# Will this change to a Trainium2 kernel pass its check?

The kernel runs 3 model parts in a row (fastc, vitl, phimoe) on the 8 cores of one Trainium2 chip. It is written with Tile and Bass and kept as a source tree under src/, which a build step joins into one file. The check builds it, runs it in the instruction-level simulator with the race detector on, and compares the outputs with a reference. The source before the change passes.

## The change

~~~diff
--- a/src/common/memory.py
+++ b/src/common/memory.py
@@ -80,7 +80,8 @@
     "vl_c": (2048, "enter", "enter"),
     "vl_rinv": (209536, "enter", "vattend"),
     "vl_up2": (12288, "enter", "enter"),
-    "vl_b_up": (12544, "enter", "mlp"),
+    "ph_gb_rows": (27648, "enter", "keys"),
+    "vl_b_up": (12544, "enter", "pattend"),
     "vl_PT0": (2048, "vattend", "vattend"),
     "vl_PT1": (6144, "vattend", "vattend"),
     "vl_mix_send": (18432, "vattend", "project"),
@@ -88,6 +89,8 @@
     "vl_xr": (24576, "enter", "project"),
     "vl_b_down": (35840, "vattend", "project"),
     "ph_cols": (210752, "keys", "pattend"),
+    "ph_gb": (210784, "keys", "pattend"),
+    "ph_own_rows": (211904, "keys", "leave"),
     "ident32": (210944, "keys", "pattend"),
     "ph_mask": (211456, "keys", "pattend"),
     "ph_tiles16": (211520, "keys", "keys"),
@@ -113,6 +116,7 @@
     "ph_last_hid": (60928, "mlp", "mlp"),
     "ph_share": (12800, "mlp", "pattend"),
     "ph_shares": (22528, "mlp", "pattend"),
+    "ph_y1T": (29184, "pattend", "leave"),
     "vl_y10": (10240, "pattend", "leave"),
     "ph_xT": (15680, "pattend", "pattend"),
     "ph_c": (15936, "pattend", "pattend"),
@@ -122,7 +126,6 @@
     "ph_cn": (16768, "pattend", "pattend"),
     "ph_scaled": (17280, "pattend", "pattend"),
     "ph_hT": (18304, "pattend", "pattend"),
-    "ph_res": (18816, "pattend", "leave"),
     "ph_raw": (18944, "pattend", "pattend"),
     "ph_qk": (19104, "pattend", "pattend"),
     "ph_vT": (19264, "pattend", "pattend"),
@@ -142,7 +145,7 @@
     "vl_y14": (12032, "leave", "leave"),
     "ph_mixT": (13376, "leave", "leave"),
     "ph_y2": (14400, "leave", "leave"),
-    "ph_y2_all": (27648, "leave", "leave"),
+    "ph_y2_all": (22528, "leave", "leave"),
 }
 def verify(sizes):
     index = STAGES.index
--- a/src/phimoe/attend.py
+++ b/src/phimoe/attend.py
@@ -65,7 +65,7 @@
         made = mix(m, h, own, Pn, v_new)
         done.at(m.pe.now(), m.const.ident, h.shares, h.avg, h.ones, h.diag, h.xT, h.sq, h.hT, h.wq, h.wk, h.wv, h.rot, h.raw, h.qk, h.keys, h.sT, h.ident32,
                 h.Pn, h.vT, h.v_new, h.PT, h.PT_new, h.values, m.arena.pairs[3])
-        done.at(made, h.xT, h.c, h.sq, h.res, h.root, h.diag, h.ident32, h.cn, h.cols.cols, h.scaled, h.hT, h.raw, h.qk, h.sT, h.s_new, h.mask, h.stats,
+        done.at(made, h.xT, h.c, h.sq, h.y1T, h.root, h.diag, h.ident32, h.cn, h.gb, h.scaled, h.hT, h.raw, h.qk, h.sT, h.s_new, h.mask, h.stats,
                 h.P, h.Pn, h.PT, h.PT_new, h.mix, m.arena.pairs[3])
         done.act = [h.vT, h.v_new, h.P, h.s_new, h.stats, m.const.half, m.arena.pairs[3]]
         done.pool = [h.root, m.const.half]
--- a/src/phimoe/leave.py
+++ b/src/phimoe/leave.py
@@ -11,13 +11,13 @@
     nc, pe, act = m.nc, m.pe, m.act
     ps = m.arena.bank(6)[0:ROWS, 0:256]
     with section(m, "ph_leave") as done:
-        for j in range(2):
-            nc.tensor.matmul(ps[:, 128 * j : 128 * j + 128], lhsT=h.res[:, j, :], rhs=m.const.ident[:, :], start=j == 0, stop=False)
+        for k in range(8):
+            nc.tensor.matmul(ps[:, k:256:8], lhsT=h.y1T[:, k, :], rhs=h.own_rows[:, :], start=k == 0, stop=False)
         for k in range(16):
             t = nc.tensor.matmul(ps, lhsT=h.mixT[:, k, :], rhs=h.wo[:, k, :], start=False, stop=k == 15)
         act.wait(pe.did(t))
         act.did(nc.scalar.copy(out=h.y2[:, :], in_=ps))
-        done.pe = [h.res, h.mixT, h.wo, m.const.ident, m.arena.pairs[3]]
+        done.pe = [h.y1T, h.own_rows, h.mixT, h.wo, m.arena.pairs[3]]
         done.act = [h.y2, m.arena.pairs[3]]
 def mix_to_all(h):
     return to_all(h.mix_all[:, :, :], h.mix[:, :], "R p f -> S p R f")
--- a/src/phimoe/prepare.py
+++ b/src/phimoe/prepare.py
@@ -12,13 +12,19 @@
         dve.did(g.memset(h.ones[:, :], 1.0))
         for j in range(4):
             self.tiles = dve.did(g.tensor_copy(out=h.tiles16[:, j, :], in_=c.ident[0:OWN, 0:OWN]))
+        dve.did(g.tensor_copy(out=h.own_rows[:, :], in_=c.ident[:, m.ds((m.pid_dve & 3) * 32, 32)]))
+        ps = m.arena.bank16(4)[:, 64:96].rearrange("p (k r) -> p k r", r=4)
+        for k in range(8):
+            last = nc.tensor.transpose(ps[:, k, :], h.gb_rows[:, k:1024:8], c.ident[0:4, 0:4])
+        dve.wait(m.pe.did(last))
+        self.gb = dve.did(g.tensor_copy(out=h.gb[:, :, :], in_=ps))
         dve.wait(h.cols.turn(m, 5))
         dve.wait(dve.did(g.tensor_scalar(h.rot[:, :], c.ident[:, :], cos, None, ALU.mult)))
         dve.did(g.tensor_scalar(h.rot[0:64, 64:128], c.ident[0:64, 0:64], sin[0:64, :], None, ALU.mult))
         dve.did(g.tensor_scalar(h.rot[64:128, 0:64], c.minus[64:128, 64:128], sin[64:128, :], None, ALU.mult))
     def mask(self, m, h):
         nc, pe, dve, ps = m.nc, m.pe, m.dve, m.arena.bank(4)[0:64, 0:OWN]
-        pe.wait(self.tiles)
+        pe.wait(self.tiles, self.gb)
         dve.wait(pe.did(nc.tensor.matmul(ps, lhsT=h.tiles16[:, :, :].rearrange("b h c -> b (h c)"), rhs=m.const.ident[0:OWN, 0:OWN], start=True, stop=True)))
         dve.did(nc.vector.tensor_scalar(h.mask[:, :], ps, 1.0, 1e30, ALU.subtract, ALU.mult))
 def turn_keys(m, h, blocks):
@@ -36,7 +42,7 @@
 def prepare(m, h):
     with section(m, "ph_prepare") as done:
         Constants(m, h).mask(m, h)
-        done.pe = [h.cols.rows, h.tiles16, m.const.ident, m.arena.pairs[2]]
-        done.dve = [h.ones, h.cols.cols, h.mask, h.rot, h.tiles16, m.const.ident, m.const.minus, m.arena.pairs[2]]
+        done.pe = [h.cols.rows, h.gb_rows, h.tiles16, m.const.ident, m.arena.pairs[2]]
+        done.dve = [h.ones, h.gb, h.own_rows, h.cols.cols, h.mask, h.rot, h.tiles16, m.const.ident, m.const.minus, m.arena.pairs[2]]
         done.pool = [h.ident32, h.avg, h.root, m.const.ident]
 
--- a/src/phimoe/rows.py
+++ b/src/phimoe/rows.py
@@ -21,7 +21,7 @@
     by_row = lambda x: x.unsqueeze(1).to_broadcast(one)
     dve.wait(dve.did(nc.vector.tensor_tensor(h.c[:, :, :], h.xT[:, :, :], by_row(mean), ALU.subtract)))
     squares = dve.did(nc.vector.tensor_tensor(h.sq[:, :, :], h.c[:, :, :], h.c[:, :, :], ALU.mult))
-    dve.did(nc.vector.tensor_copy(out=h.res[:, :, :], in_=y1[:, m.ds((m.pid_dve & 3) * 2, 2), :]))
+    dve.did(nc.vector.tensor_copy(out=h.y1T[:, :, :], in_=y1))
     own.up(2)
     var = m.arena.bank(7)[0:OWN, 32:33]
     pe.wait(squares)
@@ -37,7 +37,7 @@
     pe.wait(diag)
     dve.wait(pe.did(nc.tensor.matmul(roots, lhsT=h.ones[:, :], rhs=h.diag[:, :], start=True, stop=True)))
     dve.wait(dve.did(nc.vector.tensor_tensor(h.cn[:, :, :], h.c[:, :, :], by_row(roots), ALU.mult)))
-    gain, bias = (h.cols.cols[:, 16 * j : 16 * j + 16].rearrange("p (c k) -> p c k", c=2).unsqueeze(3).to_broadcast(wide) for j in range(2))
+    gain, bias = (h.gb[:, :, 2 * j : 2 * j + 2].rearrange("p k c -> p c k").unsqueeze(3).to_broadcast(wide) for j in range(2))
     dve.wait(dve.did(nc.vector.tensor_tensor(h.scaled[:, :, :, :], h.cn[:, :, :].unsqueeze(1).to_broadcast(wide), gain, ALU.mult)))
     t = dve.did(nc.vector.tensor_tensor(h.hT[:, :, :, :], h.scaled[:, :, :, :], bias, ALU.add))
     own.down(42)
--- a/src/phimoe/state.py
+++ b/src/phimoe/state.py
@@ -7,7 +7,9 @@
 class Phimoe:
     def __init__(self, m, stream):
         at, i = m.arena.at, m.ins
-        self.cols = Columns(m, "ph", [(k, i["phimoe_" + k]) for k in ("g_a", "b_a")], spare=2)
+        self.cols = Columns(m, "ph", [], spare=2)
+        self.gb_rows, self.gb = at("ph_gb_rows", [4, 1024], BF16), at("ph_gb", [128, 8, 4], F32)
+        self.own_rows = at("ph_own_rows", [128, 32], BF16)
         self.ident32 = at("ident32", [128, 128], F32)
         self.mask = at("ph_mask", [64, OWN], F32)
         self.tiles16 = at("ph_tiles16", [OWN, 4, OWN], BF16)
@@ -30,7 +32,7 @@
         self.diag = at("ph_diag", [OWN, OWN], F32)
         self.ones = at("ph_ones", [OWN, 128], F32)
         self.cn = at("ph_cn", [128, 8, OWN], F32)
-        self.res = at("ph_res", [128, 2, ROWS], BF16)
+        self.y1T = at("ph_y1T", [128, 8, ROWS], BF16)
         self.scaled = at("ph_scaled", [128, 2, 8, OWN], F32)
         self.hT = at("ph_hT", [128, 2, 8, OWN], BF16)
         self.raw = at("ph_raw", [128, 5, OWN], BF16)
@@ -49,13 +51,20 @@
         self.mixT = at("ph_mixT", [128, 16, ROWS], BF16)
         self.y2 = at("ph_y2", [ROWS, 256], BF16)
         self.y2_all = at("ph_y2_all", [ROWS, 2048], BF16)
-        self.wq = stream.add_at("ph_wq", 16, RING_AT + 7 * SLOT, i["phimoe_w_q"])
-        self.wk, self.wv, self.wo = (stream.add_at("ph_w" + c, s, RING_AT + b, i["phimoe_w_" + c], "kv") for c, s, b in (("k", 17, 0), ("v", 17, 4096), ("o", 18, 8192)))
+        self.wq, self.wk, self.wv = (self.weight(m, stream, k, s, b, i["phimoe_w_" + k]) for k, s, b in (("q", 16, 7 * SLOT), ("k", 17, 0), ("v", 17, 4096)))
+        self.wo = stream.add_at("ph_wo", 18, RING_AT + 8192, i["phimoe_w_o"])
+    @staticmethod
+    def weight(m, stream, k, slot, inner, src):
+        t = m.arena.on("ph_w" + k, [128, 16, src.shape[1]], BF16, RING_AT + inner)
+        stream.load("ph_w" + k, slot, t, [(t[:, :, :].rearrange("p (c k) n -> p c (k n)", c=2), src.rearrange("(c p k) n -> p c (k n)", p=128, k=8))], "q" if k == "q" else "kv")
+        return t
     def load_small(self, batch, m):
         q, i, r = m.nc.sync, m.ins, self.cols.n - 2
         table = m.nc.inline_tensor(m.np.array([[r == 7] for r in range(8)], dtype="float32"), name="ph_last_core")
         batch.load(q, self.flag, (self.flag[:, :], table[m.ds(m.pid, 1), :].to_broadcast([128, 1])))
         self.cols.load(batch, q, [(self.cols.rows[r + j : r + j + 1, c : c + 64], i[k]) for j, k in enumerate(("phimoe_cos", "phimoe_sin")) for c in (0, 64)])
+    def load_late(self, batch, q, ins):
+        batch.load(q, self.gb_rows, *[(self.gb_rows[2 * j : 2 * j + 2, :], ins["phimoe_" + k].rearrange("(c n) -> c n", c=2)) for j, k in enumerate(("g_a", "b_a"))])
     def load(self, m, done):
         for t, k in ((self.keys, "phimoe_k_past"), (self.values, "phimoe_v_past")):
             batch = Batch(m, done, k)
--- a/src/schedule.py
+++ b/src/schedule.py
@@ -57,7 +57,7 @@
     with opened(m, outs, 2, "aside") as cc:
         cc.point_to_point(m, plan, outs)
     stream.start(7, 13, 14)
-    v.load_late(m)
+    v.load_late(m, h)
     with opened(m, [v.mix_got[:, :, :]], 1) as cc:
         vl_attend.attend(m, v)
         cc.send(vl_attend.to_owners(v))
--- a/src/vitl/last.py
+++ b/src/vitl/last.py
@@ -17,7 +17,7 @@
         done.at(pe.now(), h.last_got, v.up[0])
         x = m.arena.bank(7)[:, 0:256]
         for k in range(8):
-            last = nc.tensor.transpose(x[:, ROWS * k : ROWS * k + ROWS], v.xb[rows, 128 * k : 128 * k + 128], h.ident32[rows, rows])
+            last = nc.tensor.transpose(x[:, ROWS * k : ROWS * k + ROWS], v.xb[rows, k:1024:8], h.ident32[rows, rows])
         dve.wait(pe.did(last))
         kept = dve.did(nc.vector.tensor_scalar(h.last_x[:, :], x, h.flag[:, 0:1], None, ALU.mult))
         own.up(1)
@@ -25,7 +25,7 @@
         share = m.arena.bank(6)[:, 128:384]
         for k in range(8):
             for j in range(4):
-                last = nc.tensor.matmul(share[:, ROWS * k : ROWS * k + ROWS], lhsT=v.down[0][:, j, 128 * k : 128 * k + 128], rhs=h.last_hid[:, j, :], start=j == 0, stop=j == 3)
+                last = nc.tensor.matmul(share[:, ROWS * k : ROWS * k + ROWS], lhsT=v.down[0][:, j, k:1024:8], rhs=h.last_hid[:, j, :], start=j == 0, stop=j == 3)
         dve.wait(pe.did(last), kept)
         made = dve.did(nc.vector.scalar_tensor_tensor(h.share[:, :], share, 1 / SLOPE, h.last_x[:, :], ALU.mult, ALU.add))
         done.at(pe.now(), v.xb, h.ident32, v.down[0], h.last_hid, m.arena.pairs[3])
--- a/src/vitl/state.py
+++ b/src/vitl/state.py
@@ -53,11 +53,12 @@
         rows = lambda k, h: ins[f"vitl_{k}_a"][512 * h : 512 * h + 512].rearrange("(p k) -> p k", k=4)
         batch.load(q, self.gb16, *[(self.gb16[:, j, 4 * h : 4 * h + 4], rows(k, h)) for j, k in enumerate("gb") for h in range(2)])
         batch.load(q, self.bv, (self.bv[:, :], ins["vitl_b_v"].unsqueeze(0)))
-    def load_late(self, m):
+    def load_late(self, m, h):
         q, i = m.nc.sync, m.ins
         with section(m, "vl_load_late") as done:
             batch = Batch(m, done, "late")
             batch.load(q, self.b_o, (self.b_o[0:1, :], i["vitl_b_o"].unsqueeze(0)))
             batch.load(q, self.b_down, (self.b_down[:, :], i["vitl_b_down"].unsqueeze(0).to_broadcast([128, 1024])))
+            h.load_late(batch, q, i)
             batch.end()
 
~~~

## Review

This read of src/common/memory.py is to show the offsets and stages. Which tiles lie on the bytes of ph_gb_rows in the same stages?

~~~text
$ cat -n src/common/memory.py | sed -n '1,80p'
1	STAGES = ("start", "ffn1", "heads", "attend", "conv", "ffn2", "out",
2	          "enter", "vattend", "keys", "project", "mlp",
3	          "pattend", "leave")
4	SLAB = 212_000
5	RING_AT, SLOT, RING = 61_440, 16_384, 8
6	FIXED_AT = RING_AT + RING * SLOT
7	PLAN = {
8	    "ident": (0, "start", "leave"),
9	    "minus": (256, "start", "keys"),
10	    "pick": (512, "start", "project"),
11	    "half": (1856, "start", "pattend"),
12	    "fc_early_rows": (2048, "start", "ffn1"),
13	    "fc_up_rows_f1": (6144, "start", "ffn1"),
14	    "fc_up_rows_f2": (7168, "start", "ffn1"),
15	    "fc_taps_rows": (3072, "start", "heads"),
16	    "fc_rows": (2432, "start", "heads"),
17	    "fc_bias_rows": (4096, "start", "ffn2"),
18	    "fc_angles": (9216, "start", "ffn1"),
19	    "fc_mix_got": (16000, "start", "conv"),
20	    "fc_n_stats": (18048, "start", "out"),
21	    "fc_n_mv": (18112, "start", "out"),
22	    "fc_n_rstd": (18144, "start", "out"),
23	    "fc_n_xn0": (18176, "start", "out"),
24	    "fc_n_xn1": (19200, "start", "out"),
25	    "fc_mask": (32704, "start", "conv"),
26	    "fc_xin0": (32768, "start", "ffn1"),
27	    "fc_xin1": (33792, "start", "ffn1"),
28	    "fc_rinv": (60896, "start", "attend"),
29	    "tops": (210976, "start", "vattend"),
30	    "fc_early_cols": (2304, "ffn1", "ffn1"),
31	    "fc_b_ups_f1": (2880, "ffn1", "ffn1"),
32	    "fc_b_ups_f2": (2944, "ffn1", "ffn2"),
33	    "fc_cols": (2688, "ffn1", "ffn2"),
34	    "fc_taps_cols": (3328, "ffn1", "heads"),
35	    "fc_trig": (8192, "ffn1", "ffn1"),
36	    "fc_x": (9856, "ffn1", "out"),
37	    "fc_hT": (20224, "ffn1", "ffn2"),
38	    "fc_diag": (21568, "ffn1", "conv"),
39	    "fc_trigT": (30784, "ffn1", "heads"),
40	    "fc_rot": (31424, "ffn1", "heads"),
41	    "fc_hid": (34816, "ffn1", "ffn1", "ffn2", "ffn2"),
42	    "fc_wqk": (40960, "ffn1", "heads"),
43	    "fc_qT": (53760, "ffn1", "attend"),
44	    "fc_kT": (56352, "ffn1", "attend"),
45	    "fc_V": (58912, "ffn1", "attend"),
46	    "fc_raw": (13952, "heads", "heads"),
47	    "fc_straight": (35328, "heads", "heads"),
48	    "fc_turned": (36608, "heads", "heads"),
49	    "fc_qk": (49152, "heads", "attend"),
50	    "fc_v0": (51712, "heads", "attend"),
51	    "fc_v1": (52736, "heads", "attend"),
52	    "fc_mix_send": (13952, "attend", "conv"),
53	    "fc_PT0": (32768, "attend", "attend"),
54	    "fc_PT1": (36224, "attend", "attend"),
55	    "fc_rest": (60256, "attend", "attend"),
56	    "fc_part": (60768, "attend", "attend"),
57	    "fc_bc_g_out": (6144, "conv", "out"),
58	    "fc_bc_b_out": (7168, "conv", "out"),
59	    "fc_gate": (32768, "conv", "conv"),
60	    "fc_u": (35456, "conv", "conv"),
61	    "vl_c_all0": (51200, "conv", "enter"),
62	    "vl_c_all1": (56320, "conv", "enter"),
63	    "vl_rows": (208896, "conv", "ffn2"),
64	    "vl_bv": (209984, "conv", "out"),
65	    "vl_gb16": (209408, "conv", "out"),
66	    "ph_rows": (210496, "conv", "keys"),
67	    "ph_flag": (209440, "conv", "mlp"),
68	    "vl_V": (13952, "ffn2", "vattend"),
69	    "vl_b_o": (25600, "ffn2", "project"),
70	    "fc_y00": (40960, "ffn2", "vattend"),
71	    "vl_qT": (43008, "ffn2", "vattend"),
72	    "vl_kT": (47104, "ffn2", "vattend"),
73	    "vl_cols": (209152, "ffn2", "project"),
74	    "vl_gain": (209920, "ffn2", "ffn2"),
75	    "vl_bv2": (210240, "ffn2", "enter"),
76	    "fc_cT0": (16064, "out", "enter"),
77	    "fc_cT1": (16704, "out", "enter"),
78	    "fc_y01": (41984, "out", "vattend"),
79	    "vl_bias": (209952, "out", "enter"),
80	    "vl_c": (2048, "enter", "enter"),
~~~

This read is to show the second part of the table and the verify function. Does verify reject tiles that overlap in both bytes and stages?

~~~text
$ cat -n src/common/memory.py | sed -n '81,154p'
81	    "vl_rinv": (209536, "enter", "vattend"),
82	    "vl_up2": (12288, "enter", "enter"),
83	    "vl_b_up": (12544, "enter", "mlp"),
84	    "vl_PT0": (2048, "vattend", "vattend"),
85	    "vl_PT1": (6144, "vattend", "vattend"),
86	    "vl_mix_send": (18432, "vattend", "project"),
87	    "vl_mix_got": (20480, "vattend", "mlp"),
88	    "vl_xr": (24576, "enter", "project"),
89	    "vl_b_down": (35840, "vattend", "project"),
90	    "ph_cols": (210752, "keys", "pattend"),
91	    "ident32": (210944, "keys", "pattend"),
92	    "ph_mask": (211456, "keys", "pattend"),
93	    "ph_tiles16": (211520, "keys", "keys"),
94	    "ph_rot": (211648, "keys", "pattend"),
95	    "ph_avg": (14912, "keys", "pattend"),
96	    "ph_ones": (15168, "keys", "pattend"),
97	    "vl_mixT": (22528, "project", "project"),
98	    "vl_xb": (31744, "project", "leave"),
99	    "vl_n_stats": (37888, "project", "project"),
100	    "vl_n_mv": (27648, "project", "project"),
101	    "vl_n_rstd": (27680, "project", "project"),
102	    "vl_shift": (27712, "project", "project"),
103	    "vl_n_xn0": (38016, "project", "project"),
104	    "vl_hT": (40096, "project", "pattend"),
105	    "ph_last_send": (59392, "project", "mlp"),
106	    "vl_down3": (43008, "keys", "leave"),
107	    "ph_last_got": (28672, "project", "mlp"),
108	    "vl_hid0": (2048, "mlp", "leave"),
109	    "vl_hid1": (4096, "mlp", "leave"),
110	    "vl_hid2": (6144, "mlp", "leave"),
111	    "vl_hid3": (8192, "mlp", "leave"),
112	    "ph_last_x": (59904, "mlp", "mlp"),
113	    "ph_last_hid": (60928, "mlp", "mlp"),
114	    "ph_share": (12800, "mlp", "pattend"),
115	    "ph_shares": (22528, "mlp", "pattend"),
116	    "vl_y10": (10240, "pattend", "leave"),
117	    "ph_xT": (15680, "pattend", "pattend"),
118	    "ph_c": (15936, "pattend", "pattend"),
119	    "ph_sq": (16448, "pattend", "pattend"),
120	    "ph_diag": (16704, "pattend", "pattend"),
121	    "ph_root": (13312, "keys", "pattend"),
122	    "ph_cn": (16768, "pattend", "pattend"),
123	    "ph_scaled": (17280, "pattend", "pattend"),
124	    "ph_hT": (18304, "pattend", "pattend"),
125	    "ph_res": (18816, "pattend", "leave"),
126	    "ph_raw": (18944, "pattend", "pattend"),
127	    "ph_qk": (19104, "pattend", "pattend"),
128	    "ph_vT": (19264, "pattend", "pattend"),
129	    "ph_v_new": (19296, "pattend", "pattend"),
130	    "ph_sT": (19552, "pattend", "pattend"),
131	    "ph_s_new": (20064, "pattend", "pattend"),
132	    "ph_P": (20128, "pattend", "pattend"),
133	    "ph_Pn": (21216, "pattend", "pattend"),
134	    "ph_PT": (21760, "pattend", "pattend"),
135	    "ph_PT_new": (22016, "pattend", "pattend"),
136	    "ph_stats": (22144, "pattend", "pattend"),
137	    "ph_mix": (22176, "pattend", "leave"),
138	    "ph_mix_all": (26624, "pattend", "leave"),
139	    "vl_y11": (10752, "pattend", "leave"),
140	    "vl_y12": (11264, "leave", "leave"),
141	    "vl_y13": (11776, "leave", "leave"),
142	    "vl_y14": (12032, "leave", "leave"),
143	    "ph_mixT": (13376, "leave", "leave"),
144	    "ph_y2": (14400, "leave", "leave"),
145	    "ph_y2_all": (27648, "leave", "leave"),
146	}
147	def verify(sizes):
148	    index = STAGES.index
149	    spans = [(name, at, at + sizes[name], index(held[i]), index(held[i + 1])) for name, (at, *held) in PLAN.items() for i in range(0, len(held), 2)]
150	    for i, (name, lo, hi, first, last) in enumerate(spans):
151	        assert hi <= RING_AT or lo >= FIXED_AT + SLOT and hi <= SLAB, name
152	        for other, lo2, hi2, first2, last2 in spans[i + 1 :]:
153	            apart = hi <= lo2 or hi2 <= lo or last < first2 or last2 < first
154	            assert apart, f"{name} and {other} want the same bytes at the same time"
~~~

This read of src/schedule.py is to show the order of the parts and where the late load and the phimoe preparation stand. Between which opened groups does load_late run?

~~~text
$ cat -n src/schedule.py | sed -n '1,80p'
1	from src.common.exchange import in_written_order, on_core_0, opened
2	from src.common.names import BF16, SP
3	from src.common.stream import Stream
4	from src.fastc import attend as fc_attend
5	from src.fastc.conv import conv
6	from src.fastc.config import EPS
7	from src.fastc.ffn import ffn, then_norm
8	from src.fastc.final import rows_plan, second_group, store_rows, then_out, to_next, turn_out
9	from src.fastc.qkv import queries_keys, to_heads, values, values_to_heads
10	from src.fastc.start import Meanwhile, load_small, other_diagonals, start
11	from src.fastc.state import Fastc
12	from src.phimoe import attend as ph_attend
13	from src.phimoe.leave import collect, leave, mix_to_all, y2_of_all
14	from src.phimoe.prepare import prepare, turn_keys
15	from src.phimoe.rows import shares_to_all
16	from src.phimoe.state import Phimoe
17	from src.vitl import attend as vl_attend
18	from src.vitl.config import PIECES
19	from src.vitl.enter import enter
20	from src.vitl.fold import Fold, fold_bias_now
21	from src.vitl.last import last_mlp
22	from src.vitl.mlp import Own, rest
23	from src.vitl.project import last_to_all, project, turn_bias
24	from src.vitl.state import Vitl
25	def fastc(m, f, v, h, stream):
26	    start(m, f, stream)
27	    ffn(m, f, f.xin, "f1", f.f1up, f.f1down, Meanwhile(m, f), then_norm(m, f, EPS), 3)
28	    with opened(m, [f.qT[0:64, :], f.kT[0:64, :]], 2) as cc:
29	        queries_keys(m, f)
30	        cc.send(*to_heads(f))
31	    with opened(m, [f.V[:, :, 0:64]], 3, "values") as cc:
32	        values(m, f)
33	        cc.send(*values_to_heads(f))
34	    other_diagonals(m, f)
35	    stream.start(3, 4, 5, 6, behind=(f.kT, f.V))
36	    with opened(m, [f.mix_got[0:84, :, :]], 1) as cc:
37	        fc_attend.attend(m, f)
38	        cc.send(fc_attend.to_owners(f))
39	    stream.start(8, 9, behind=(f.mix_got,))
40	    load_small(m, f, v, h)
41	    with opened(m, [c[:, :, :, :] for c in v.c_all], 2) as cc:
42	        conv(m, f)
43	        stream.start(10, 11)
44	        ffn(m, f, f.x, "f2", f.f2up, f.f2down, Fold(m, v), then_out(m, f), 5)
45	        turn_out(m, f, 0)
46	        cc.send(to_next(f, v, 0))
47	        second_group(m, f)
48	        fold_bias_now(m, v)
49	        turn_keys(m, h, (0, 1))
50	        turn_out(m, f, 1)
51	        cc.send(to_next(f, v, 1))
52	def vitl(m, f, v, h, stream, y0_all):
53	    turn_bias(m, v)
54	    enter(m, v)
55	    stream.start(12, behind=v.c_all)
56	    plan, outs = rows_plan(f, v, y0_all)
57	    with opened(m, outs, 2, "aside") as cc:
58	        cc.point_to_point(m, plan, outs)
59	    stream.start(7, 13, 14)
60	    v.load_late(m)
61	    with opened(m, [v.mix_got[:, :, :]], 1) as cc:
62	        vl_attend.attend(m, v)
63	        cc.send(vl_attend.to_owners(v))
64	    store_rows(m, f, y0_all)
65	    prepare(m, h)
66	    turn_keys(m, h, (2, 3))
67	    stream.start(15, behind=(v.mix_got,))
68	    own = Own(m, v)
69	    with opened(m, [h.last_got[:, :, :]], 1, "last") as cc:
70	        project(m, v, h)
71	        last_to_all(m, h, cc)
72	    with opened(m, [h.shares[:, :, :]], 1) as cc:
73	        last_mlp(m, v, h, own)
74	        cc.send(shares_to_all(h))
75	    stream.start(16, 17, 18, behind=(h.shares,))
76	    return own
77	def phimoe(m, v, h, own):
78	    store = m.nc.sync.dma_start
79	    rows = m.outs[1][:, :].rearrange("(r p) f -> p r f", p=128)
80	    def y1_out(i):
~~~

This read of src/phimoe/prepare.py is to show the Constants class before the change. Which engine runs each instruction and what does each wait for?

~~~text
$ cat -n src/phimoe/prepare.py | sed -n '1,41p'
1	from src.common.engines import section
2	from src.common.names import ALU
3	from src.phimoe.config import OWN
4	class Constants:
5	    def __init__(self, m, h):
6	        nc, dve, pool, c = m.nc, m.dve, m.pool, m.const
7	        g, r = nc.vector, h.cols.n - 2
8	        cos, sin = h.cols.cols[:, r : r + 1], h.cols.cols[:, r + 1 : r + 2]
9	        pool.did(nc.gpsimd.tensor_copy(out=h.ident32[:, :], in_=c.ident[:, :]))
10	        for t, value in ((h.avg, 1 / 1024), (h.root, 1.0)):
11	            pool.did(nc.gpsimd.memset(t[:, :], value))
12	        dve.did(g.memset(h.ones[:, :], 1.0))
13	        for j in range(4):
14	            self.tiles = dve.did(g.tensor_copy(out=h.tiles16[:, j, :], in_=c.ident[0:OWN, 0:OWN]))
15	        dve.wait(h.cols.turn(m, 5))
16	        dve.wait(dve.did(g.tensor_scalar(h.rot[:, :], c.ident[:, :], cos, None, ALU.mult)))
17	        dve.did(g.tensor_scalar(h.rot[0:64, 64:128], c.ident[0:64, 0:64], sin[0:64, :], None, ALU.mult))
18	        dve.did(g.tensor_scalar(h.rot[64:128, 0:64], c.minus[64:128, 64:128], sin[64:128, :], None, ALU.mult))
19	    def mask(self, m, h):
20	        nc, pe, dve, ps = m.nc, m.pe, m.dve, m.arena.bank(4)[0:64, 0:OWN]
21	        pe.wait(self.tiles)
22	        dve.wait(pe.did(nc.tensor.matmul(ps, lhsT=h.tiles16[:, :, :].rearrange("b h c -> b (h c)"), rhs=m.const.ident[0:OWN, 0:OWN], start=True, stop=True)))
23	        dve.did(nc.vector.tensor_scalar(h.mask[:, :], ps, 1.0, 1e30, ALU.subtract, ALU.mult))
24	def turn_keys(m, h, blocks):
25	    nc, pe, act = m.nc, m.pe, m.act
26	    with section(m, "ph_keys") as done:
27	        for j in blocks:
28	            b = j % 2
29	            ps = m.arena.bank16(b)
30	            for n in range(8):
31	                t = nc.tensor.transpose(ps[:, n * 128 : n * 128 + 128], h.keys[:, 4 * j + n // 2, n % 2, :], m.const.ident[:, :])
32	            act.wait(pe.did(t))
33	            t = act.did(nc.scalar.copy(out=h.keys[:, 4 * j : 4 * j + 4, :, :].rearrange("p b t k -> p (b t k)"), in_=ps))
34	            done.at(t, h.keys, m.arena.pairs[0])
35	        done.pe = [h.keys, m.const.ident, m.arena.pairs[0]]
36	def prepare(m, h):
37	    with section(m, "ph_prepare") as done:
38	        Constants(m, h).mask(m, h)
39	        done.pe = [h.cols.rows, h.tiles16, m.const.ident, m.arena.pairs[2]]
40	        done.dve = [h.ones, h.cols.cols, h.mask, h.rot, h.tiles16, m.const.ident, m.const.minus, m.arena.pairs[2]]
41	        done.pool = [h.ident32, h.avg, h.root, m.const.ident]
~~~

ph_gb_rows spans the bytes 27648 to 29696 (4 rows of 1024 BF16) and ends in keys, while ph_last_got at 28672 starts in project. Verify rejects tiles that overlap in both bytes and stages. load_late stands between two opened groups. Hazards: reuse of bytes, lost waits on DMA, PSUM bank 4, feature order, b_up, strided start flag. How does section report its tiles?

~~~text
$ cat -n src/common/engines.py | sed -n '1,51p'
1	from contextlib import contextmanager
2	class Line:
3	    def __init__(self, sem, engine):
4	        self.engine, self.sem, self.n, self.seen = engine, sem, 0, {}
5	    def did(self, ins):
6	        ins.then_inc(self.sem, 1)
7	        self.n += 1
8	        return self, self.n
9	    def wait(self, *ticks):
10	        for tick in ticks:
11	            if tick is None:
12	                continue
13	            line, n = tick
14	            if self.seen.get(line, 0) < n:
15	                self.engine.wait_ge(line.sem, n)
16	                self.seen[line] = n
17	    def now(self):
18	        return self, self.n
19	class Done:
20	    def __init__(self):
21	        self.pe, self.act, self.dve, self.pool, self.more = [], [], [], [], {}
22	    def at(self, tick, *tensors):
23	        line, n = tick
24	        self.more.setdefault((line.sem, n), []).extend(tensors)
25	@contextmanager
26	def section(m, name):
27	    lines = {"pe": m.pe, "act": m.act, "dve": m.dve, "pool": m.pool}
28	    for line in lines.values():
29	        line.n, line.seen = 0, {}
30	    done, table = Done(), {}
31	    with m.tc.tile_critical(name=name, done=table):
32	        yield done
33	        for key, line in lines.items():
34	            tensors = getattr(done, key)
35	            assert line.n > 0 or not tensors, (name, key)
36	            if line.n:
37	                table.setdefault((line.sem, line.n), []).extend(whole(t) for t in tensors)
38	        for key, tensors in done.more.items():
39	            table.setdefault(key, []).extend(whole(t) for t in tensors)
40	def whole(t):
41	    return t[(slice(None),) * len(t.shape)]
42	class Banks:
43	    def __init__(self, m, banks):
44	        self.m, self.banks, self.turn, self.free = m, banks, 0, {}
45	    def take(self):
46	        b = self.banks[self.turn % len(self.banks)]
47	        self.turn += 1
48	        self.m.pe.wait(self.free.get(b))
49	        return b
50	    def give(self, b, tick):
51	        self.free[b] = tick
~~~

The schedule showed last_got and shares as targets of opened exchanges. This read is to show src/common/exchange.py. How is the target that other cores write into passed to the collective?

~~~text
$ cat -n src/common/exchange.py | sed -n '1,62p'
1	from contextlib import contextmanager
2	from concourse import mybir
3	from concourse.replica_groups import get_cc_xor_peer_info
4	from src.common.names import EVERYONE
5	class Opened:
6	    def __init__(self, cc):
7	        self.cc, self.sems = cc, iter(cc.sems)
8	    def send(self, *moves):
9	        for out, src, kind, pattern, sizes in moves:
10	            sem = next(self.sems)
11	            inc = self.cc.remote_dma_broadcast_einops(out, src, remote_sem=sem, sizes=sizes, exact_deps=True, **{kind: pattern})
12	            self.cc.wait_inc(sem, inc, acquire=[out])
13	    def gather(self, m, *moves):
14	        sems = [next(self.sems) for _ in moves]
15	        for arm in m.tc.SwitchCoreId([mybir.EngineType.Pool], n=128):
16	            rank = arm.logical % 8
17	            if not rank:
18	                self.cc.wait_entry_barrier(synchronizes=[out for out, _ in moves])
19	            for sem, (out, src) in zip(sems, moves):
20	                if rank:
21	                    self.cc.remote_dma(out[:, rank, :], src, remote_sem=sem, **route(arm, 0))
22	                else:
23	                    inc = sum(route(arm, r)["dma_engine_mask"].bit_count() for r in range(1, 8))
24	                    self.cc.wait_inc(sem, inc, acquire=[out])
25	    def point_to_point(self, m, plan, outs):
26	        sems = [next(self.sems) for _ in outs]
27	        for arm in m.tc.SwitchCoreId([mybir.EngineType.Pool], n=128):
28	            rank = arm.logical % 8
29	            for to, n, out, src in plan[rank]:
30	                self.cc.remote_dma(out, src, remote_sem=sems[n], **route(arm, to))
31	            if not plan[rank]:
32	                self.cc.wait_entry_barrier(synchronizes=outs)
33	            for n, out in enumerate(outs):
34	                inc = sum(route(arm, r)["dma_engine_mask"].bit_count() for r in range(8) for to, k, *_ in plan[r] if (to, k) == (rank, n))
35	                if inc:
36	                    self.cc.wait_inc(sems[n], inc, acquire=[out])
37	    def from_core(self, m, rank, out, src):
38	        sem = next(self.sems)
39	        for arm in m.tc.SwitchCoreId([mybir.EngineType.Pool], n=128):
40	            if arm.logical % 8 == rank:
41	                for r in (0, 1, 2, 3, 4, 5, 6, 7):
42	                    self.cc.remote_dma(out, src, remote_sem=sem, **route(arm, r))
43	            else:
44	                self.cc.wait_entry_barrier(synchronizes=[out])
45	            self.cc.wait_inc(sem, route(arm, rank)["dma_engine_mask"].bit_count(), acquire=[out])
46	@contextmanager
47	def opened(m, outs, sends, stream=None):
48	    with m.tc.collective(replica_groups=EVERYONE, shared_outs=outs, sems=sends, stream=stream) as cc:
49	        yield Opened(cc)
50	def route(arm, rank):
51	    to = get_cc_xor_peer_info(arm.logical, arm.logical % 8 ^ rank)
52	    return dict(pid=to.peer_pid, routing_id=to.peer_routing_id, dma_engine_mask=to.peer_dma_mask)
53	def on_core_0(m, engine):
54	    for arm in m.tc.SwitchCoreId([engine], n=128):
55	        if arm.logical % 8 == 0:
56	            yield
57	def in_written_order(m):
58	    return m.tc.manual_schedule(engines={mybir.EngineType.Pool, mybir.EngineType.SP})
59	def to_all(out, src, pattern, **sizes):
60	    return out, src, "repeat", pattern, sizes or None
61	def swap(out, src, pattern, **sizes):
62	    return out, src, "rearrange", pattern, sizes or None
~~~

The first part of the schedule ended inside the phimoe function. This read is to show the rest. In which order do attend, leave and the exchange of y2_all run?

~~~text
$ cat -n src/schedule.py | sed -n '77,109p'
77	def phimoe(m, v, h, own):
78	    store = m.nc.sync.dma_start
79	    rows = m.outs[1][:, :].rearrange("(r p) f -> p r f", p=128)
80	    def y1_out(i):
81	        cols = slice(PIECES[i][0], PIECES[i][0] + PIECES[i][1])
82	        store(out=rows[:, 0, cols], in_=v.y1[i][:, :])
83	        store(out=rows[:, 1:8, cols], in_=h.y1_all[i][:, 1:8, :])
84	    y1 = [(h.y1_all[i][:, :, :], v.y1[i][:, :]) for i in range(len(PIECES))]
85	    with opened(m, [out for out, _ in y1[:2]], 2, "aside") as cc:
86	        ph_attend.attend(m, h, own)
87	        cc.gather(m, *y1[:2])
88	    with opened(m, [h.mix_all[:, :, :]], 1) as cc:
89	        cc.send(mix_to_all(h))
90	    with opened(m, [*(out for out, _ in y1[2:]), h.y2_all[:, :]], len(PIECES) - 1, "aside") as cc:
91	        rest(m, v, own, 32 - own.k)
92	        cc.gather(m, y1[2])
93	        collect(m, h)
94	        rest(m, v, own, 64)
95	        leave(m, h)
96	        cc.gather(m, *y1[3:], (y2_of_all(h), h.y2[:, :]))
97	    for _ in on_core_0(m, SP):
98	        for i in range(len(PIECES)):
99	            y1_out(i)
100	        store(out=m.outs[2][:, 0:256], in_=h.y2[:, :])
101	        store(out=m.outs[2][:, 256:2048], in_=h.y2_all[:, 256:2048])
102	def run(m):
103	    y0_all = m.nc.dram_tensor("y0_all", [1280, 512], BF16)
104	    stream = Stream(m)
105	    f, v, h = Fastc(m, stream), Vitl(m, stream), Phimoe(m, stream)
106	    m.arena.check()
107	    with in_written_order(m):
108	        fastc(m, f, v, h, stream)
109	        phimoe(m, v, h, vitl(m, f, v, h, stream, y0_all))
~~~

The diff shows only parts of src/phimoe/rows.py. This read is to show the file whole. What shape does y1 have?

~~~text
$ cat -n src/phimoe/rows.py | sed -n '1,44p'
1	from src.common.exchange import to_all
2	from src.common.names import ALU
3	from src.phimoe.config import EPS, OWN, ROWS
4	def shares_to_all(h):
5	    return to_all(h.shares[:, :, :], h.share[:, :], "R p f -> S p R f")
6	def rows(m, h, own):
7	    nc, pe, dve, pool = m.nc, m.pe, m.dve, m.pool
8	    half, wide, one = m.pid_dve & 1, [128, 2, 8, OWN], [128, 8, OWN]
9	    y1 = m.arena.bank(6)[:, 0:256]
10	    for r in range(8):
11	        last = nc.tensor.matmul(y1, lhsT=m.const.ident[:, :], rhs=h.shares[:, r, :], start=r == 0, stop=r == 7)
12	    y1 = y1.rearrange("p (k t) -> p k t", t=ROWS)
13	    dve.wait(pe.did(last))
14	    t = dve.did(nc.vector.tensor_copy(out=h.xT[:, :, :], in_=y1[:, :, m.ds(half * OWN, OWN)]))
15	    own.up(1)
16	    mean = m.arena.bank(7)[:, 0:OWN]
17	    pe.wait(t)
18	    for k in range(8):
19	        last = nc.tensor.matmul(mean, lhsT=h.avg[:, :], rhs=h.xT[:, k, :], start=k == 0, stop=k == 7)
20	    dve.wait(pe.did(last))
21	    by_row = lambda x: x.unsqueeze(1).to_broadcast(one)
22	    dve.wait(dve.did(nc.vector.tensor_tensor(h.c[:, :, :], h.xT[:, :, :], by_row(mean), ALU.subtract)))
23	    squares = dve.did(nc.vector.tensor_tensor(h.sq[:, :, :], h.c[:, :, :], h.c[:, :, :], ALU.mult))
24	    dve.did(nc.vector.tensor_copy(out=h.res[:, :, :], in_=y1[:, m.ds((m.pid_dve & 3) * 2, 2), :]))
25	    own.up(2)
26	    var = m.arena.bank(7)[0:OWN, 32:33]
27	    pe.wait(squares)
28	    for k in range(8):
29	        last = nc.tensor.matmul(var, lhsT=h.sq[:, k, :], rhs=h.avg[:, 0:1], start=k == 0, stop=k == 7)
30	    dve.wait(pe.did(last))
31	    pool.wait(dve.did(nc.vector.tensor_scalar(h.root[0:OWN, 0:1], var, EPS, None, ALU.add)))
32	    dve.wait(pool.did(nc.gpsimd.tensor_tensor(h.root[:, 1:2], h.root[:, 0:1], m.const.half[:, 0:1], ALU.pow)))
33	    diag = dve.did(nc.vector.tensor_scalar(h.diag[:, :], h.ident32[0:OWN, 0:OWN], h.root[0:OWN, 1:2], None, ALU.mult))
34	    own.up(1)
35	    own.down(6)
36	    roots = m.arena.bank(7)[:, 64 : 64 + OWN]
37	    pe.wait(diag)
38	    dve.wait(pe.did(nc.tensor.matmul(roots, lhsT=h.ones[:, :], rhs=h.diag[:, :], start=True, stop=True)))
39	    dve.wait(dve.did(nc.vector.tensor_tensor(h.cn[:, :, :], h.c[:, :, :], by_row(roots), ALU.mult)))
40	    gain, bias = (h.cols.cols[:, 16 * j : 16 * j + 16].rearrange("p (c k) -> p c k", c=2).unsqueeze(3).to_broadcast(wide) for j in range(2))
41	    dve.wait(dve.did(nc.vector.tensor_tensor(h.scaled[:, :, :, :], h.cn[:, :, :].unsqueeze(1).to_broadcast(wide), gain, ALU.mult)))
42	    t = dve.did(nc.vector.tensor_tensor(h.hT[:, :, :, :], h.scaled[:, :, :, :], bias, ALU.add))
43	    own.down(42)
44	    return t
~~~

The diff shows only one hunk of src/phimoe/attend.py. This read is to show the file. Which tiles does the section report, and is shares among them?

~~~text
$ cat -n src/phimoe/attend.py | sed -n '1,72p'
1	from src.common.engines import section
2	from src.common.names import ACT, ALU, AXIS_X
3	from src.phimoe.config import OWN, SCALE
4	from src.phimoe.qkv import qkv
5	from src.phimoe.rows import rows
6	def scores(m, h, own, qk, v_new):
7	    nc, pe, dve = m.nc, m.pe, m.dve
8	    q = h.qk[:, 0:4, :]
9	    pe.wait(qk)
10	    ps = m.arena.bank(6)[0:64, 128 : 128 + OWN]
11	    new = pe.did(nc.tensor.matmul(ps, lhsT=q.rearrange("p h b -> p (h b)"), rhs=h.qk[:, 4, :], start=True, stop=True))
12	    pe.wait(v_new)
13	    by_key = m.arena.bank(7)[:, 128:256].rearrange("p (t h b) -> p t h b", t=2, b=OWN)
14	    for b in range(OWN):
15	        for t in range(2):
16	            last = nc.tensor.matmul(by_key[:, t, :, b], lhsT=h.keys[:, b, t, :], rhs=q[:, :, b], start=True, stop=True)
17	    dve.wait(new)
18	    s_new = dve.did(nc.vector.tensor_tensor(h.s_new[:, :], ps, h.mask[:, :], ALU.add))
19	    dve.wait(pe.did(last))
20	    sT = dve.did(nc.vector.tensor_copy(out=h.sT[:, :, :], in_=by_key.rearrange("p t h b -> p t (h b)")))
21	    own.down(4)
22	    pe.wait(sT)
23	    for t in range(2):
24	        last = nc.tensor.transpose(m.arena.bank(6)[0:64, 256 + t * 128 : 384 + t * 128], h.sT[:, t, :], h.ident32[:, :])
25	    return pe.did(last), s_new
26	def softmax(m, h, rows, s_new):
27	    nc, act, dve, st = m.nc, m.act, m.dve, h.stats
28	    past = m.arena.bank(6)[0:64, 256:512]
29	    dve.wait(s_new)
30	    dve.did(nc.vector.tensor_reduce(out=st[:, 1:2], in_=h.s_new[:, :], axis=AXIS_X, op=ALU.max))
31	    dve.wait(rows)
32	    dve.wait(dve.did(nc.vector.tensor_reduce(out=st[:, 0:1], in_=past, axis=AXIS_X, op=ALU.max)))
33	    act.wait(dve.did(nc.vector.tensor_scalar(st[:, 2:3], st[:, 0:1], st[:, 1:2], -SCALE, ALU.max, ALU.mult)))
34	    act.did(nc.scalar.activation(out=h.P[:, 0:256], in_=past, func=ACT.Exp, scale=SCALE, bias=st[:, 2:3], accum_out=st[:, 3:4]))
35	    t = act.did(nc.scalar.activation(out=h.P[:, 256:272], in_=h.s_new[:, :], func=ACT.Exp, scale=SCALE, bias=st[:, 2:3], accum_out=st[:, 4:5]))
36	    dve.wait(t)
37	    dve.wait(dve.did(nc.vector.tensor_tensor(st[:, 5:6], st[:, 3:4], st[:, 4:5], ALU.add)))
38	    dve.wait(dve.did(nc.vector.reciprocal(st[:, 6:7], st[:, 5:6])))
39	    return dve.did(nc.vector.tensor_scalar(h.Pn[:, :], h.P[:, :], st[:, 6:7], None, ALU.mult))
40	def mix(m, h, own, Pn, v_new):
41	    nc, pe, act, dve = m.nc, m.pe, m.act, m.dve
42	    ps = m.arena.bank16(7)[:, 512:704]
43	    pe.wait(Pn, v_new)
44	    for t in range(2):
45	        nc.tensor.transpose(ps[:, t * 64 : t * 64 + 64], h.Pn[:, t * 128 : t * 128 + 128], m.const.ident[0:64, 0:64])
46	    dve.wait(pe.did(nc.tensor.transpose(ps[0:OWN, 128:192], h.Pn[:, 256:272], m.const.ident[0:64, 0:64])))
47	    dve.did(nc.vector.tensor_copy(out=h.PT_new[:, :], in_=ps[0:OWN, 128:192]))
48	    t = dve.did(nc.vector.tensor_copy(out=h.PT[:, :, :].rearrange("p t c -> p (t c)"), in_=ps[:, 0:128]))
49	    own.down(4)
50	    out = m.arena.bank(6)[:, 0:64]
51	    cols, weights = out.rearrange("p (h b) -> p h b", b=OWN), h.PT[:, :, :].rearrange("p t (h b) -> p t h b", b=OWN)
52	    pe.wait(v_new, t)
53	    nc.tensor.matmul(out, lhsT=h.v_new[:, :], rhs=h.PT_new[:, :], start=True, stop=False)
54	    for b in range(OWN):
55	        for t in range(2):
56	            last = nc.tensor.matmul(cols[:, :, b], lhsT=h.values[:, b, t, :], rhs=weights[:, t, :, b], start=False, stop=b == OWN - 1 and t == 1)
57	    dve.wait(pe.did(last))
58	    return dve.did(nc.vector.tensor_copy(out=h.mix[:, :], in_=out))
59	def attend(m, h, own):
60	    with section(m, "ph_attend") as done:
61	        own.begin(done)
62	        qk, v_new = qkv(m, h, own, rows(m, h, own))
63	        Pn = softmax(m, h, *scores(m, h, own, qk, v_new))
64	        own.down(18)
65	        made = mix(m, h, own, Pn, v_new)
66	        done.at(m.pe.now(), m.const.ident, h.shares, h.avg, h.ones, h.diag, h.xT, h.sq, h.hT, h.wq, h.wk, h.wv, h.rot, h.raw, h.qk, h.keys, h.sT, h.ident32,
67	                h.Pn, h.vT, h.v_new, h.PT, h.PT_new, h.values, m.arena.pairs[3])
68	        done.at(made, h.xT, h.c, h.sq, h.res, h.root, h.diag, h.ident32, h.cn, h.cols.cols, h.scaled, h.hT, h.raw, h.qk, h.sT, h.s_new, h.mask, h.stats,
69	                h.P, h.Pn, h.PT, h.PT_new, h.mix, m.arena.pairs[3])
70	        done.act = [h.vT, h.v_new, h.P, h.s_new, h.stats, m.const.half, m.arena.pairs[3]]
71	        done.pool = [h.root, m.const.half]
72	        own.end()
~~~

Section reports tensors through done, and the attend list now names y1T and gb. The exchanges pass shared outs to the collective. This read of src/vitl/state.py is to show the sizes of vl_b_o, vl_xr, vl_mix_got, vl_b_up and vl_xb. Do any reach into 27648 to 29696?

~~~text
$ cat -n src/vitl/state.py | sed -n '1,62p'
1	from src.common.columns import Columns
2	from src.common.engines import section
3	from src.common.names import BF16, F32
4	from src.common.norms import Norm
5	from src.common.stream import Batch
6	from src.common.memory import RING_AT, SLOT
7	from src.vitl.config import PIECES
8	class Vitl:
9	    def __init__(self, m, stream):
10	        at, i = m.arena.at, m.ins
11	        keys = ["g_m", "b_m", "b_up", "b_q", "b_k"]
12	        self.cols = Columns(m, "vl", [(k, i["vitl_" + k]) for k in keys])
13	        self.gb16 = at("vl_gb16", [128, 2, 8], BF16)
14	        self.gain = at("vl_gain", [128, 8], F32)
15	        self.bias = at("vl_bias", [128, 2], F32)
16	        self.bv = at("vl_bv", [1, 128], BF16)
17	        self.bv2 = at("vl_bv2", [128, 128], BF16)
18	        self.rinv = at("vl_rinv", [128, 4], F32)
19	        self.c_all = [at(f"vl_c_all{j}", [128, 8, 4, 80], BF16) for j in range(2)]
20	        self.c = at("vl_c", [128, 4, 1024], BF16)
21	        self.qT = at("vl_qT", [128, 2, 1024], BF16)
22	        self.kT = at("vl_kT", [128, 2, 1024], BF16)
23	        self.V = at("vl_V", [128, 8, 2, 66], BF16)
24	        self.PT = [at(f"vl_PT{j}", [128, 8, 256], BF16) for j in range(2)]
25	        self.mix_send = at("vl_mix_send", [128, 8, 2, 64], BF16)
26	        self.mix_got = at("vl_mix_got", [128, 8, 128], BF16)
27	        self.mixT = at("vl_mixT", [128, 8, 128], BF16)
28	        self.xr = at("vl_xr", [128, 512], BF16)
29	        self.b_o = at("vl_b_o", [128, 1024], BF16)
30	        self.b_down = at("vl_b_down", [128, 1024], BF16)
31	        self.xb = at("vl_xb", [128, 1024], F32)
32	        self.norm = Norm(m, "vl_n", 128, 1, 1024)
33	        self.shift = at("vl_shift", [128, 1], F32)
34	        self.hT = at("vl_hT", [128, 8, 128], BF16)
35	        self.hid = [at(f"vl_hid{j}", [128, 8, 128], BF16) for j in range(4)]
36	        self.y1 = [at(f"vl_y1{i}", [128, width], BF16) for i, (_, width, _) in enumerate(PIECES)]
37	        self.raw, self.folded = (stream.place(n, 6, b, k, width) for n, b, k, width in (("vl_raw", 0, 24, 128), ("vl_folded", 6144, 4, 384)))
38	        self.low = m.arena.on("vl_low", [128, 384], F32, RING_AT + 6 * SLOT + 9216)
39	        stream.load("vl_raw", 6, self.raw, [(self.raw[:, 8 * j + 4 * h : 8 * j + 4 * h + 4, :], i["vitl_w_" + k][512 * h : 512 * h + 512, :].rearrange("(p k) n -> p k n", k=4))
40	                                            for j, k in enumerate("qkv") for h in range(2)])
41	        self.wo = stream.add("vl_wo", 7, 0, i["vitl_w_o"])
42	        up, down = (i["vitl_w_" + k].rearrange("(k p) n -> p k n", p=128) for k in ("up", "down"))
43	        self.up = [stream.place(f"vl_up{j}", 8 + j, 0, 8, 1024) for j in range(4)]
44	        self.down = [stream.place(f"vl_down{j}", 12 + j, 0, 8, 1024) for j in range(3)] + [at("vl_down3", [128, 8, 1024], BF16)]
45	        for j in range(4):
46	            parts = [(0, m.pid, 4), (4, (m.pid & 6) + ((m.pid + 1) & 1), 4)] if j == 0 else [(0, ((m.pid & 6) + 2 * j) & 6, 8)]
47	            stream.load(f"vl_up{j}", 8 + j, self.up[j], [(self.up[j][:, :, 128 * t : 128 * (t + n)], up[:, :, m.ds(u * 512, 128 * n)]) for t, u, n in parts])
48	            stream.load(f"vl_down{j}", 12 + j, self.down[j], [(self.down[j][:, t : t + n, :], down[:, m.ds(u * 4, n), :]) for t, u, n in parts])
49	        self.up2 = at("vl_up2", [128, 2, 32], F32)
50	        self.b_up = at("vl_b_up", [128, 32], F32)
51	    def load(self, batch, q, ins):
52	        self.cols.load(batch, q)
53	        rows = lambda k, h: ins[f"vitl_{k}_a"][512 * h : 512 * h + 512].rearrange("(p k) -> p k", k=4)
54	        batch.load(q, self.gb16, *[(self.gb16[:, j, 4 * h : 4 * h + 4], rows(k, h)) for j, k in enumerate("gb") for h in range(2)])
55	        batch.load(q, self.bv, (self.bv[:, :], ins["vitl_b_v"].unsqueeze(0)))
56	    def load_late(self, m):
57	        q, i = m.nc.sync, m.ins
58	        with section(m, "vl_load_late") as done:
59	            batch = Batch(m, done, "late")
60	            batch.load(q, self.b_o, (self.b_o[0:1, :], i["vitl_b_o"].unsqueeze(0)))
61	            batch.load(q, self.b_down, (self.b_down[:, :], i["vitl_b_down"].unsqueeze(0).to_broadcast([128, 1024])))
62	            batch.end()
~~~

The sizes show vl_b_o ending at 27648 and no reach beyond. The layout of wq, wk and wv changes to a row order of c, p, k. This read of src/phimoe/qkv.py is to show their readers. Which index of hT is paired with which index of the weights?

~~~text
$ cat -n src/phimoe/qkv.py | sed -n '1,30p'
1	from src.common.names import ACT
2	from src.phimoe.config import OWN
3	def qkv(m, h, own, ready):
4	    nc, pe, act, dve = m.nc, m.pe, m.act, m.dve
5	    hT = h.hT[:, :, :, :].rearrange("p c k t -> p (c k) t")
6	    pe.wait(ready)
7	    raw_ps, v_ps, ready = m.arena.bank(6)[:, 256 : 256 + 5 * OWN], m.arena.bank(7)[:, 32 : 32 + OWN], []
8	    for j in range(6):
9	        w, c = (h.wq, j * 128) if j < 4 else ((h.wk, h.wv)[j - 4], 0)
10	        ps = raw_ps[:, j * OWN : (j + 1) * OWN] if j < 5 else v_ps
11	        for k in range(16):
12	            t = nc.tensor.matmul(ps, lhsT=w[:, k, c : c + 128], rhs=hT[:, k, :], start=k == 0, stop=k == 15)
13	        if j > 3:
14	            ready.append(pe.did(t))
15	    act.did(nc.scalar.activation(out=h.stats[:, 7:8], in_=m.const.half[0:64, 0:1], func=ACT.Exp))
16	    dve.wait(ready[0])
17	    raw = dve.did(nc.vector.tensor_copy(out=h.raw[:, :, :].rearrange("p h b -> p (h b)"), in_=raw_ps))
18	    act.wait(ready[1])
19	    vT = act.did(nc.scalar.copy(out=h.vT[:, :], in_=v_ps))
20	    own.down(6)
21	    turned = m.arena.bank(6)[:, 336 : 336 + 5 * OWN]
22	    pe.wait(raw)
23	    dve.wait(pe.did(nc.tensor.matmul(turned, lhsT=h.rot[:, :], rhs=h.raw[:, :, :], start=True, stop=True)))
24	    qk = dve.did(nc.vector.tensor_copy(out=h.qk[:, :, :].rearrange("p h b -> p (h b)"), in_=turned))
25	    pv = m.arena.bank16(7)[0:OWN, 128:256]
26	    pe.wait(vT)
27	    act.wait(pe.did(nc.tensor.transpose(pv, h.vT[:, :], m.const.ident[:, :])))
28	    v_new = act.did(nc.scalar.copy(out=h.v_new[:, :], in_=pv))
29	    own.down(4)
30	    return qk, v_new
~~~

Reader qkv pairs k of w with (c k) of hT. The leave function starts accumulation on strided columns with a start flag on the first of eight. This grep in docs is to point to the pages on the start flag. Does start cover the whole bank or just the written elements?

~~~text
$ grep -rnE 'start=|start flag|zero region|accumulat' docs
(library or docs, not printed)
~~~

The psum lines of docs/trainium-docs/memories/02-psum.md (lines 13, 14) say that start clears the flags of the whole bank for the written quadrants, so the strided accumulation is sound. Does the check agree that the changed kernel passes?

## Verdict

1. The change moves y1 to the feature order 8p+k, loads gains and biases as four late rows, and builds the residual in ph_leave from y1T and own_rows.
2. Order: last.py takes every eighth column of xb and down, starting at k; w_q, w_k and w_v use (c p k), and qkv.py lines 5 to 12 pair (c k) with it. gb[p,k,r] is gb_rows[r,8p+k]. own_rows picks p = 32(pid&3)+j, and columns k+8j give feature 256(pid&3)+8j+k, as before.
3. Bytes: gb_rows lies on 27648 to 29696; vl_b_o ends at 25600+2048 = 27648. The norm tiles and last_got on those bytes start in project, after prepare, which reports gb_rows under done.pe. last_got is a shared out with an entry barrier. y1T ends at 29184+512 = 29696; y2_all spans 22528 to 26624, over shares, reported in attend before that exchange opens.
4. The longer stage of b_up overlaps no tile (12544+128 is below 12800).
5. Bank 4: the mask matmul waits for self.gb. Its bytes are 0 to 64, the transposes use 128 to 192.
6. Start flag: 02-psum.md says start clears the flags, not the data, of the whole bank in the quadrants written, so the first write to each strided column with start False overwrites.
7. Open: Tile's own code for section entry waits was not read. They likely hold. The outcome is likely a pass.

Forecast: passes.

## The check

~~~text
tile_stack_fastc_vitl_phimoe.py: 39 modules, 2016 lines
Relative error of output 0 in the simulator: 3.701e-03
Relative error of output 1 in the simulator: 4.550e-03
Relative error of output 2 in the simulator: 5.669e-03
1 passed
~~~

## What the pass rests on

The check passed with relative errors of 3.701e-03, 4.550e-03 and 5.669e-03. The gains and biases now pass through bank 4, and the DVE copy into gb follows eight PE transposes within one section. Does the kernel fail when the DVE wait for the last transpose alone is taken away, with its increment kept?

In Constants of src/phimoe/prepare.py the DVE wait on the last transpose orders the PE writes of bank 4 before the DVE copy into h.gb. Both lie in the section ph_prepare, whose accesses are ordered by hand with these counts. The later DVE wait on h.cols.turn comes after the copy, and the PE wait on self.gb orders just the opposite direction, copy before mask matmul. Without the wait, the copy can read the 64 bytes of bank 4 while the transposes still write them, so the race detector should report a data race between the copy and a transpose.

~~~diff
--- a/src/phimoe/prepare.py
+++ b/src/phimoe/prepare.py
@@ -16,7 +16,7 @@
         ps = m.arena.bank16(4)[:, 64:96].rearrange("p (k r) -> p k r", r=4)
         for k in range(8):
             last = nc.tensor.transpose(ps[:, k, :], h.gb_rows[:, k:1024:8], c.ident[0:4, 0:4])
-        dve.wait(m.pe.did(last))
+        m.pe.did(last)
         self.gb = dve.did(g.tensor_copy(out=h.gb[:, :, :], in_=ps))
         dve.wait(h.cols.turn(m, 5))
         dve.wait(dve.did(g.tensor_scalar(h.rot[:, :], c.ident[:, :], cos, None, ALU.mult)))
~~~

The build should succeed and the run should fail with PsumBankConflict on the PSUM tensor banks45, between a PE transpose of gb_rows and the DVE copy into ph_gb.

~~~text
tile_stack_fastc_vitl_phimoe.py: 39 modules, 2016 lines
E   concourse.bass_interp.WorkerRaceCondition: Worker process crashed during simulation: 1 (exit code 1), 2 (exit code 1), 3 (exit code 1), 4 (exit code 1), 5 (exit code 1), 6 (exit code 1), 7 (exit code 1), 8 (exit code 1)
E   Worker 1 raised bass_rust.PsumBankConflict: PSUM bank conflict (core 0): DVE READ(banks45) and the earlier PE WRITE(banks45) both use PSUM bank 4, partitions 0-31, and nothing orders them: the earlier instruction is PE instruction #1233 and engine DVE is only synchronized with PE instructions through #1225. Two engines may not access one 2048-byte PSUM bank within the same 32-partition quadrant at the same time, reads included and whether or not their bytes overlap (here partitions 0-127 on PE and 0-127 on DVE): the bank is one single-ported RAM per partition and the hardware does not arbitrate. On trn2 the NEFF runs to completion and NRT reports TRAINIUM_NC_ERROR_TYPE_PSUM_COLLISION (NRT_EXEC_COMPLETED_WITH_ERR, code 1004), a colliding read can return corrupted data and a colliding Activation or DVE write is mostly dropped; measured for every pairing of a PE write, an Activation read or write and a DVE read or write in one block, clean across quadrants and across banks. Order the two with a semaphore wait, or put them on different banks. (neuron-cc's scheduler fences such pairs,
E   Prior Instruction I-3646 :  PE Matmult out=[dt.bfloat16@banks45_set+92:[[2048, 128], [1, 4]]] in=[dt.bfloat16@timed_kernel/ident_94_set:[[128, 4], [1, 4]], dt.bfloat16@timed_kernel/ph_gb_rows_223_set+7:[[1024, 4], [8, 128]]] start_tensor_calc=True stop_tensor_calc=True is_transpose=True tile_size=(32, 128) tile_position=(0, 0)  update:S[did_pe]++1 layer=timed_kernel
E   Current Instruction I-3647 : DVE TensorCopy out=[dt.float32@timed_kernel/ph_gb_224_set:[[32, 128], [1, 32]]] in=[dt.bfloat16@banks45_set+64:[[2048, 128], [1, 32]]]  update:S[did_dve]++1 layer=timed_kernel
E   Prior WRITE AP: PhysicalAccessPattern(ap=[[2048, 128], [1, 4]], offset=92, dtype=dt.bfloat16, dynamic_ap_info=None, memref='banks45', memsetref='banks45_set', shape_register=None, bass_ap=None)
E   Current READ AP: PhysicalAccessPattern(ap=[[2048, 128], [1, 32]], offset=64, dtype=dt.bfloat16, dynamic_ap_info=None, memref='banks45', memsetref='banks45_set', shape_register=None, bass_ap=None)
E   Prior Instruction Traceback:
E     File "test_sim_stack_fastc_vitl_phimoe.py", line 1161, in test_tile_stack_fastc_vitl_phimoe
E       _rtest()
E     File "test_sim_stack_fastc_vitl_phimoe.py", line 867, in test_tile_stack_fastc_vitl_phimoe
E       _ret = tile_stack_fastc_vitl_phimoe_kernel(tc, ins, outs)
E     File "src/main.py:12, in tile_stack_fastc_vitl_phimoe_kernel
E       schedule__run(common_machine__Machine(tc, ins, outs))
E     File "src/schedule.py:109, in schedule__run
E       schedule__phimoe(m, v, h, schedule__vitl(m, f, v, h, stream, y0_all))
E     File "src/schedule.py:65, in schedule__vitl
E       phimoe_prepare__prepare(m, h)
E     File "src/phimoe/prepare.py:44, in phimoe_prepare__prepare
E       phimoe_prepare__Constants(m, h).mask(m, h)
E     File "src/phimoe/prepare.py:18, in __init__
E       last = nc.tensor.transpose(ps[:, k, :], h.gb_rows[:, k:1024:8], c.ident[0:4, 0:4])
E   Current Instruction Traceback:
E     File "test_sim_stack_fastc_vitl_phimoe.py", line 1161, in test_tile_stack_fastc_vitl_phimoe
E       _rtest()
E     File "test_sim_stack_fastc_vitl_phimoe.py", line 867, in test_tile_stack_fastc_vitl_phimoe
E       _ret = tile_stack_fastc_vitl_phimoe_kernel(tc, ins, outs)
E     File "src/main.py:12, in tile_stack_fastc_vitl_phimoe_kernel
E       schedule__run(common_machine__Machine(tc, ins, outs))
E     File "src/schedule.py:109, in schedule__run
E       schedule__phimoe(m, v, h, schedule__vitl(m, f, v, h, stream, y0_all))
E     File "src/schedule.py:65, in schedule__vitl
E       phimoe_prepare__prepare(m, h)
E     File "src/phimoe/prepare.py:44, in phimoe_prepare__prepare
E       phimoe_prepare__Constants(m, h).mask(m, h)
E     File "src/phimoe/prepare.py:20, in __init__
E       self.gb = dve.did(g.tensor_copy(out=h.gb[:, :, :], in_=ps))
E   (The other workers' errors are in this exception's `raised`, and on stderr.)
1 failed
~~~

## Why

In src/phimoe/prepare.py, eight PE transposes bring gb_rows into bank 4, and DVE copies the result into h.gb after waiting for the last of them on the PE semaphore. With just that wait removed and the increment kept, worker 1 raised PsumBankConflict on banks45 between PE instruction #1233, the last transpose, and this copy; DVE was synchronized with PE only through #1225. The runs do not isolate the late load, the feature order, the moved tiles or the PE wait on self.gb.

Where ph_prepare had DVE read what PE had written to bank 4, the source before the change and the version that passed made DVE wait for the last PE instruction writing it, and the run without the wait before the copy into h.gb failed.

Read before the verdict: src/common/memory.py:1-80, src/common/memory.py:81-154, src/schedule.py:1-80, src/phimoe/prepare.py:1-41, src/common/engines.py:1-51, src/common/exchange.py:1-62, src/schedule.py:77-109, src/phimoe/rows.py:1-44, src/phimoe/attend.py:1-72, src/vitl/state.py:1-62, src/phimoe/qkv.py:1-30.
